# Will this change to a Trainium2 kernel pass its check?

The kernel runs 3 model parts in a row (sana, mpt1b, qwenmoe) on the 8 cores of one Trainium2 chip. It is written with Tile and Bass and kept as a source tree under src/, which a build step joins into one file. The check builds it, runs it in the instruction-level simulator with the race detector on, and compares the outputs with a reference. The source before the change passes.

## The change

~~~diff
--- a/src/schedule.py
+++ b/src/schedule.py
@@ -42,9 +42,9 @@
                 m_ln_in.keep_residual(k, i)
             stream.issue(k, [*m_ups, *m_first[3:4], *m_downs[0:2]])
             mpt_attention(k)
+            mpt_mlp(k)
             m_ln_mid.wait_shared(k, k.nc.sync)
             stream.issue(k, [*m_downs[2:4], *q_first])
-            mpt_mlp(k)
         for t in range(4):
             store_rows(k, 0, t, k.buf[f"y0_{t}"])
         with section(k, "tokens"):
@@ -188,17 +188,16 @@
     m_ln_mid.root(k, 1)
     m_ln_mid.normalize(k, 1)
     m_out.step(k, 2)
-    m_ln_mid.turn(k, 1)
-    pe.warm(k, 12, 5)
-    m_ln_mid.root(k, 2)
-    m_ln_mid.normalize(k, 2)
-    m_ln_mid.turn(k, 2)
-    pe.warm(k, 12, 5)
 def mpt_mlp(k):
     acts.use(k, acts.GELU)
     q_project.load(k)
-    for g in range(2):
-        m_up.step(k, 0, g)
+    pe.warm(k, 12, 5)
+    m_up.step(k, 0, 0)
+    m_ln_mid.turn(k, 1)
+    m_ln_mid.root(k, 2)
+    m_ln_mid.normalize(k, 2)
+    m_up.step(k, 0, 1)
+    m_ln_mid.turn(k, 2)
     for g in range(2):
         m_up.turn(k, 0, g)
     for c in range(4):
~~~

## Review

In what order does src/schedule.py issue streams, attention and the MLP?

~~~text
$ cat -n src/schedule.py | sed -n '1,80p'
1	from contextlib import ExitStack
2	from src.common import acts, consts, exchange, pe, stream
3	from src.common.arena import open_arena, place
4	from src.common.kit import Kit, P
5	from src.common.section import section
6	from src.mpt1b import alibi, attend, qkv
7	from src.mpt1b import config as mpt
8	from src.mpt1b import down as m_down
9	from src.mpt1b import ln_in as m_ln_in
10	from src.mpt1b import ln_mid as m_ln_mid
11	from src.mpt1b import out as m_out
12	from src.mpt1b import plan as m_plan
13	from src.mpt1b import up as m_up
14	from src.qwenmoe import attend as q_attend
15	from src.qwenmoe import keys
16	from src.qwenmoe import out as q_out
17	from src.qwenmoe import plan as q_plan
18	from src.qwenmoe import project as q_project
19	from src.qwenmoe import rows as q_rows
20	from src.sana import down, ln_in, ln_mid, mix, out, plan, project, state, up
21	ROW_SENDS = (1 + 4 * 8) + 3 * 3 + 3
22	SENDS = (1 + 4 * 8) + (3 * 5 + 1) + 4
23	def store_rows(k, out, t, name):
24	    k.nc.sync.dma_start(out=k.outs[out][t * P : (t + 1) * P, :], in_=name.rearrange("p r c -> p (r c)"))
25	def run(tc, ins, outs):
26	    with ExitStack() as stack:
27	        k = Kit(tc, ins, outs)
28	        open_arena(stack, k)
29	        consts.tables(k)
30	        alibi.table(k)
31	        for buffers in (consts.BUFFERS, plan.BUFFERS, m_plan.BUFFERS, m_plan.MLP_BUFFERS, q_plan.EARLY_BUFFERS, q_plan.BUFFERS):
32	            place(k, buffers)
33	        first = plan.loads(k)
34	        m_first, m_ups, m_downs = m_plan.loads(k)
35	        q_keys, q_first, q_last = q_plan.loads(k)
36	        stream.place_loads(k, [*first, *m_first, *q_keys, *m_ups, *m_downs, *q_first, *q_last])
37	        with section(k, "rows"):
38	            sana_loads(k, [*first, *q_keys, *m_first[0:3]])
39	            sana_attention(k)
40	            sana_mlp(k)
41	            for i in range(3):
42	                m_ln_in.keep_residual(k, i)
43	            stream.issue(k, [*m_ups, *m_first[3:4], *m_downs[0:2]])
44	            mpt_attention(k)
45	            m_ln_mid.wait_shared(k, k.nc.sync)
46	            stream.issue(k, [*m_downs[2:4], *q_first])
47	            mpt_mlp(k)
48	        for t in range(4):
49	            store_rows(k, 0, t, k.buf[f"y0_{t}"])
50	        with section(k, "tokens"):
51	            qwen_scores(k, q_last)
52	        store_rows(k, 1, 0, k.buf["m.y1_0"])
53	        with section(k, "decode"):
54	            qwen_mix(k)
55	        for i in (1, 2):
56	            store_rows(k, 1, i, k.buf[f"m.y1_{i}"])
57	        k.nc.sync.dma_start(out=outs[2][:, :], in_=k.buf["q.y2"][:].rearrange("t r c -> t (r c)"))
58	def sana_loads(k, loads):
59	    exchange.open_doors(k)
60	    plan.load_rests(k)
61	    ln_in.load(k, 0, k.nc.scalar)
62	    k.core = k.nc.sync.partition_id()
63	    k.head0 = plan.first_column(k.nc.sync, k.core)
64	    stream.issue(k, loads[0:1])
65	    ln_in.load(k, 1, k.nc.sync)
66	    project.load_head_rows(k)
67	    stream.issue(k, loads[1:2])
68	    consts.load(k)
69	    project.load_column_rows(k)
70	    for t in (2, 3):
71	        ln_in.load(k, t, k.nc.sync)
72	    stream.issue(k, loads[2:3])
73	    out.load(k)
74	    stream.issue(k, loads[3:])
75	def sana_attention(k):
76	    acts.use(k, acts.LOG_EXP)
77	    state.clear(k)
78	    ln_mid.clear(k)
79	    up.clear(k)
80	    ln_in.measure(k, 0)
~~~

Which calls stand around the moved lines in src/schedule.py?

~~~text
$ cat -n src/schedule.py | sed -n '120,199p'
120	    pe.warm(k, 10, 2)
121	    out.step(k, 0)
122	    out.step(k, 1)
123	    ln_mid.root(k, 0)
124	    out.step(k, 2)
125	    ln_mid.normalize(k, 0)
126	    pe.warm(k, 6, 2)
127	    ln_mid.turn(k, 0)
128	    ln_mid.root(k, 1)
129	    ln_mid.normalize(k, 1)
130	    out.step(k, 3)
131	    ln_mid.turn(k, 1)
132	    keys.turn(k, 2)
133	    ln_mid.root(k, 2)
134	    ln_mid.normalize(k, 2)
135	    pe.warm(k, 10, 2)
136	    ln_mid.turn(k, 2)
137	    pe.warm(k, 8, 2)
138	    up.step(k, 0)
139	    ln_mid.root(k, 3)
140	    ln_mid.normalize(k, 3)
141	    ln_mid.turn(k, 3)
142	    up.step(k, 1)
143	    up.turn(k, 0)
144	    keys.turn(k, 3)
145	    up.step(k, 2)
146	    up.turn(k, 1)
147	    keys.turn(k, 4)
148	    up.turn(k, 2)
149	    pe.warm(k, 8, 2)
150	    up.step(k, 3)
151	    keys.turn(k, 5)
152	    up.turn(k, 3)
153	    acts.use(k, acts.LOG_EXP)
154	    pe.warm(k, 8, 2)
155	    down.step(k, 0)
156	    keys.turn(k, 6)
157	    pe.warm(k, 10, 2)
158	    keys.turn(k, 7)
159	    for i in range(1, 4):
160	        down.step(k, i)
161	def mpt_attention(k):
162	    m_ln_in.measure(k, 0)
163	    m_ln_in.normalize(k, 0)
164	    pe.warm(k, 24, 2)
165	    m_ln_in.turn(k, 0)
166	    pe.warm(k, 20, 2)
167	    for i in range(3):
168	        qkv.keys(k, i)
169	        if i < 2:
170	            m_ln_in.measure(k, i + 1)
171	            m_ln_in.normalize(k, i + 1)
172	        if i:
173	            attend.score(k, i - 1)
174	        if i < 2:
175	            m_ln_in.turn(k, i + 1)
176	        qkv.values(k, i)
177	        qkv.turn(k, i)
178	        if i:
179	            attend.mix(k, i - 1)
180	    attend.score(k, 2)
181	    m_out.step(k, 0)
182	    q_rows.send_residual(k)
183	    attend.mix(k, 2)
184	    m_ln_mid.root(k, 0)
185	    m_ln_mid.normalize(k, 0)
186	    m_out.step(k, 1)
187	    m_ln_mid.turn(k, 0)
188	    m_ln_mid.root(k, 1)
189	    m_ln_mid.normalize(k, 1)
190	    m_out.step(k, 2)
191	    m_ln_mid.turn(k, 1)
192	    pe.warm(k, 12, 5)
193	    m_ln_mid.root(k, 2)
194	    m_ln_mid.normalize(k, 2)
195	    m_ln_mid.turn(k, 2)
196	    pe.warm(k, 12, 5)
197	def mpt_mlp(k):
198	    acts.use(k, acts.GELU)
199	    q_project.load(k)
~~~

The hazards so far are arena bytes and activation tables. The diff showed m_ln_mid steps reordered around m_up.step. What do wait_shared, root, normalize and turn of src/mpt1b/ln_mid.py touch?

~~~text
$ cat -n src/mpt1b/ln_mid.py | sed -n '1,17p'
1	from src.common import ln_cols
2	from src.common.exchange import arrival, gather_rows
3	from src.mpt1b.config import COLS, F_MID, G_M
4	NORM = ln_cols.ColumnNorm("mmid", COLS, F_MID, (128, 128), G_M, None)
5	def share(k, i):
6	    ln_cols.share(k, NORM, i, k.buf["m.x1"][:, i, :])
7	def root(k, i):
8	    ln_cols.root(k, NORM, i)
9	def normalize(k, i):
10	    ln_cols.normalize(k, NORM, i, k.buf["m.x1"][:, i, :], k.buf["m.zs"])
11	def turn(k, i):
12	    b = k.buf
13	    ln_cols.turn(k, NORM, i, b["m.zs"], [b["m.h2O"][:, i, 0:128], b["m.h2O"][:, i, 128:256]])
14	    gather_rows(k, b["m.h2T"][:, i].rearrange("p (r g) f -> p r (g f)", g=2), b["m.h2O"][:, i, :], arrival(k, "mh2", i))
15	def wait_shared(k, engine):
16	    for i in range(3):
17	        engine.wait_ge(arrival(k, NORM.tag, i), 16)
~~~

The change puts m_up.step(k, 0, 0) ahead of the second turn. Which rows or columns does src/mpt1b/up.py read in a step?

~~~text
$ cat -n src/mpt1b/up.py | sed -n '1,29p'
1	from src.common.exchange import arrival
2	from src.common.kit import ACT, BF, P
3	from src.common.pe import chain, flip
4	from src.common.stream import filled
5	from src.mpt1b.config import CHUNKS, F_UP, UP
6	def step(k, i, g):
7	    nc, b, n = k.nc, k.buf, UP[i][g]
8	    if g == 0:
9	        nc.tensor.wait_ge(arrival(k, "mh2", i), 16)
10	    if i == 0:
11	        for j in range(4):
12	            nc.tensor.wait_ge(filled(k, f"m.up{j}"), 16)
13	    nc.tensor.wait_ge(k.free[n % 4], n // 4)
14	    pairs = [(b["m.h2T"][:, i, c, :], b[f"m.up{c // 4}"][:, c % 4, 512 * g : 512 * (g + 1)]) for c in range(CHUNKS)]
15	    chain(nc, k.bank[n % 4][:, :], pairs).then_inc(k.full[n % 4], 1)
16	    if i:
17	        m = F_UP[i - 1][g]
18	        nc.scalar.wait_ge(k.full[4 + m % 3], m // 3 + 1)
19	    nc.scalar.wait_ge(k.full[n % 4], n // 4 + 1)
20	    nc.scalar.activation(b["m.hid"][:, g, :], k.bank[n % 4][:, :], ACT.Gelu_apprx_tanh).then_inc(k.free[n % 4], 1)
21	def turn(k, i, g):
22	    nc, b, n, m = k.nc, k.buf, UP[i][g], F_UP[i][g]
23	    bank = k.bank[4 + m % 3][:].bitcast(BF)
24	    nc.tensor.wait_ge(k.free[n % 4], n // 4 + 1)
25	    nc.tensor.wait_ge(k.free[4 + m % 3], m // 3)
26	    flip(nc, bank, [b["m.hid"][:, g, P * j : P * (j + 1)] for j in range(4)], b["ident"]).then_inc(k.full[4 + m % 3], 1)
27	    nc.vector.wait_ge(k.full[4 + m % 3], m // 3 + 1)
28	    out = b["m.hidT"][:, i, 4 * g : 4 * g + 4, :].rearrange("p r f -> p (r f)")
29	    nc.vector.tensor_copy(out, bank[:, 0:512]).then_inc(k.free[4 + m % 3], 1)
~~~

The schedule named m_plan.loads and MLP_BUFFERS as placements. Where does src/mpt1b/plan.py place buffers and weight loads?

~~~text
$ cat -n src/mpt1b/plan.py | sed -n '1,64p'
1	from src.common.kit import BF, F32, P
2	from src.common.stream import narrow
3	from src.mpt1b.config import CHUNKS, COLS, DIM, MID, QK, TILES
4	from src.sana import config as sana
5	CORE = ("core_a", "core_b", "hbm")
6	SHARDS = {
7	    "mpt1b_w_q": (None, CORE), "mpt1b_w_k": (None, CORE), "mpt1b_w_v": (None, CORE), "mpt1b_w_o": (None, CORE),
8	    "mpt1b_g_m": (CORE,), "mpt1b_w_up": (None, CORE), "mpt1b_w_down": (CORE, None), "mpt1b_slope": (CORE,),
9	}
10	BUFFERS = {
11	    "m.h": ("a", 0, (P, TILES, CHUNKS, P), BF),
12	    "m.mixT": ("b", 4608, (P, TILES, CHUNKS, P), BF),
13	    "m.h2T": ("a", 0, (P, TILES, CHUNKS, P), BF),
14	    "m.res": ("keep", 4832, (P, TILES, COLS), BF),
15	    "m.x1": ("keep", 7072, (P, TILES, COLS), F32),
16	    "m.alibi": ("keep", 13120, (P, 2, 384), F32),
17	    "m.slope": ("keep", 16192, (P, 2), BF),
18	    "m.neg": ("keep", 17472, (P, 2), F32),
19	    "mmidst": ("keep", 16224, (P, TILES, 1, 6), F32),
20	    "mmidgot": ("keep", 16320, (P, TILES, 8, 6), F32),
21	    "mlnst": ("keep", 16896, (P, TILES, 4, 6), F32),
22	    "mlnmv": ("keep", 17184, (P, TILES, 2), F32),
23	    "mlntmp": ("keep", 17216, (P, TILES), F32),
24	    "mlnr": ("keep", 17248, (P, TILES), F32),
25	    "mmidmv": ("keep", 17280, (P, TILES, 2), F32),
26	    "mmidtmp": ("keep", 17312, (P, TILES), F32),
27	    "mmidr": ("keep", 17344, (P, TILES), F32),
28	    "m.max": ("keep", 17376, (P, 6), F32),
29	    "m.sum": ("keep", 17408, (P, 6), F32),
30	    "m.inv": ("keep", 17440, (P, 6), F32),
31	    "m.qkT": ("work", 0, (P, 4, TILES * P), BF),
32	    "m.v": ("work", 3072, (P, TILES, COLS), BF),
33	    "m.s": ("work", 4608, (P, 2, 384), F32),
34	    "m.p": ("work", 7680, (P, 2, 384), BF),
35	    "m.pT": ("work", 9216, (P, 2, 384), BF),
36	    "m.mixO": ("work", 10976, (P, TILES, COLS), BF),
37	    "m.zs": ("work", 14048, (P, 2, COLS), BF),
38	    "m.h2O": ("work", 15200, (P, TILES, COLS), BF),
39	    "m.z": ("work", 24736, (P, 2, DIM), BF),
40	    "m.gap": ("work", 24736, (P, 2, 384), F32),
41	    "m.qk": ("work", 32928, (P, 2, 512), BF),
42	}
43	MLP_BUFFERS = {
44	    "m.part": ("b", 0, (P, TILES, DIM), BF),
45	    "m.got": ("work", 24736, (P, 2, 8, COLS), BF),
46	    "m.y1_0": ("a", 0, (P, 8, COLS), BF),
47	    "m.y1_1": ("a", 4096, (P, 8, COLS), BF),
48	    "m.ys": ("work", 12512, (P, TILES, COLS), BF),
49	    "m.hid": ("work", 32928, (P, 2, 512), BF),
50	    "m.hidT": ("work", 16736, (P, TILES, 8, P), BF),
51	    "m.y1_2": ("a", 8192, (P, 8, COLS), BF),
52	}
53	def _chunks(source):
54	    return lambda slot: [(slot[:, :, :], source.rearrange("(c p) n -> p c n", p=P))]
55	def loads(k):
56	    i, square, w = k.ins, (CHUNKS, COLS), k.ins["mpt1b_w_up"]
57	    places = {"v": (10, None), "q": (0, sana.KV + 6), "k": (1, sana.KV + 7), "o": (11, None)}
58	    first = [(f"m.w{n}", narrow(j), square, _chunks(i[f"mpt1b_w_{n}"][:, :]), after) for n, (j, after) in places.items()]
59	    free = (sana.QUERY + 3, sana.OUT + 3, sana.OUT + 3, sana.UP + 3)
60	    up = [(f"m.up{j}", narrow(2 + j), (4, MID), _chunks(w[512 * j : 512 * (j + 1), :]), free[j]) for j in range(4)]
61	    w = i["mpt1b_w_down"]
62	    free = (sana.DOWN + 3, sana.DOWN + 3, QK[2], QK[2])
63	    down = [(f"m.down{j}", narrow((6, 7, 0, 1)[j]), (2, DIM), _chunks(w[COLS * j : COLS * (j + 1), :]), free[j]) for j in range(4)]
64	    return first, up, down
~~~

The m_ln_mid wrapper shows root, normalize and turn resting on src/common/ln_cols.py. Which semaphores, banks and engines do those steps use?

~~~text
$ cat -n src/common/ln_cols.py | sed -n '1,50p'
1	from dataclasses import dataclass
2	from src.common.consts import EPS
3	from src.common.exchange import arrival, gather_rows
4	from src.common.kit import ACT, ALU
5	from src.common.norm import inverse_root_on_pool, stats
6	from src.common.outbox import turn_out
7	@dataclass(frozen=True)
8	class ColumnNorm:
9	    tag: str
10	    cols: int
11	    flips: tuple
12	    blocks: tuple
13	    gain: int
14	    bias: int | None
15	def share(k, s, i, x):
16	    nc, b, sem = k.nc, k.buf, k.sem(s.tag + "_s")
17	    stats(nc, b[s.tag + "st"][:, i], x, s.cols).then_inc(sem, 1)
18	    nc.gpsimd.wait_ge(sem, i + 1)
19	    gather_rows(k, b[s.tag + "got"][:, i], b[s.tag + "st"][:, i, 0, :], arrival(k, s.tag, i))
20	def root(k, s, i):
21	    nc, b, v, mv = k.nc, k.buf, k.sem(s.tag + "_v"), b_of(k, s, "mv")
22	    square = b[s.tag + "tmp"][:, i : i + 1]
23	    nc.vector.wait_ge(arrival(k, s.tag, i), 16)
24	    nc.vector.bn_aggr(mv[:, i, :], b[s.tag + "got"][:, i].rearrange("p r s -> p (r s)")).then_inc(v, 1)
25	    nc.vector.wait_ge(v, 2 * i + 1)
26	    nc.vector.tensor_scalar(square, mv[:, i, 1:2], EPS[0], None, ALU.add).then_inc(v, 1)
27	    nc.gpsimd.wait_ge(v, 2 * i + 2)
28	    inverse_root_on_pool(k, b[s.tag + "r"][:, i : i + 1], square).then_inc(k.sem(s.tag + "_p"), 1)
29	def normalize(k, s, i, x, z):
30	    nc, b, mv = k.nc, k.buf, b_of(k, s, "mv")
31	    nc.vector.wait_ge(k.sem(s.tag + "_p"), i + 1)
32	    if i >= 2:
33	        m = s.flips[i - 2]
34	        nc.vector.wait_ge(k.full[4 + m % 3], m // 3 + 1)
35	    half, inverse = z[:, i % 2, 0 : s.cols], b[s.tag + "r"][:, i : i + 1]
36	    nc.vector.tensor_scalar(half, x, mv[:, i, 0:1], inverse, ALU.subtract, ALU.mult).then_inc(k.sem(s.tag + "_z"), 1)
37	def b_of(k, s, what):
38	    return k.buf[s.tag + what]
39	def turn(k, s, i, z, outs):
40	    nc, b = k.nc, k.buf
41	    m = s.flips[i]
42	    nc.tensor.wait_ge(k.sem(s.tag + "_z"), i + 1)
43	    bank = turn_out(k, m, z[:, i % 2, :], s.blocks)
44	    nc.scalar.wait_ge(k.full[4 + m % 3], m // 3 + 1)
45	    for g, w in enumerate(s.blocks):
46	        gain = b["cols"][0:w, s.gain + g : s.gain + g + 1]
47	        bias = 0.0 if s.bias is None else b["cols"][0:w, s.bias + g : s.bias + g + 1]
48	        last = nc.scalar.activation(outs[g], bank[0:w, 128 * g : 128 * g + 128], ACT.Identity, bias=bias, scale=gain)
49	    last.then_inc(k.free[4 + m % 3], 1)
50	    nc.gpsimd.wait_ge(k.free[4 + m % 3], m // 3 + 1)
~~~

The up and norm steps take counts from configuration. What numbers does src/mpt1b/config.py give to each bank user?

~~~text
$ cat -n src/mpt1b/config.py | sed -n '1,13p'
1	TILES = 3
2	DIM = 2048
3	CHUNKS = 16
4	COLS = 256
5	HEAD = 128
6	SCALE = 0.088388348
7	MID = 1024
8	QK, V, SCORE, ATTEND, OUT = (28, 30, 36), (29, 33, 39), (31, 37, 42), (34, 40, 45), (44, 47, 48)
9	UP = ((49, 50), (55, 56), (69, 71))
10	DOWN = ((51, 52, 53, 54), (61, 64, 65, 68), (72, 74, 75, 76))
11	LN_IN, PROBS, F_MID, F_UP = 36, 45, (51, 52, 53), ((54, 55), (56, 58), (62, 63))
12	TURN, REDUCE, SIDE_END = 2, 5, 8
13	G_A, G_M = 42, 58
~~~

The schedule loads Qwen data inside mpt_mlp, now before the shared wait on sync. What do load and project in src/qwenmoe/project.py issue and wait for?

~~~text
$ cat -n src/qwenmoe/project.py | sed -n '1,47p'
1	from src.common.arena import SIDE
2	from src.common.kit import ALU
3	from src.common.pe import chain
4	from src.common.stream import filled
5	from src.mpt1b.config import REDUCE
6	from src.qwenmoe.config import ANGLE_PARTS, BIAS_PARTS, CHUNKS, COLS, QK, RMS, ROWS, TOKENS, V
7	def load(k):
8	    nc, b, i = k.nc, k.buf, k.ins
9	    for j, name in enumerate("qkv"):
10	        source = i[f"qwenmoe_b_{name}"][:].unsqueeze(0).to_broadcast([TOKENS, COLS])
11	        nc.scalar.dma_start(out=b["q.bias"][:, COLS * j : COLS * (j + 1)], in_=source).then_inc(k.sem("q.bias"), 16)
12	    for name in ("cos", "sin"):
13	        source = i["qwenmoe_" + name][:, :].to_broadcast([TOKENS, 64])
14	        nc.scalar.dma_start(out=b["q." + name][:], in_=source).then_inc(k.sem("q.angles"), 16)
15	def keep_residual(k):
16	    k.nc.sync.wait_ge(k.free[SIDE], REDUCE + 1)
17	    k.nc.sync.dma_start(out=k.buf["q.res"][:], in_=k.buf["m.ys"][1:ROWS:2, 0, :]).then_inc(k.sem("q.res"), 16)
18	def project(k):
19	    nc, b = k.nc, k.buf
20	    nc.tensor.wait_ge(k.free[4 + RMS % 3], RMS // 3 + 1)
21	    for n, names in ((QK, "qk"), (V, "v")):
22	        nc.tensor.wait_ge(k.free[n % 4], n // 4)
23	        for g, name in enumerate(names):
24	            nc.tensor.wait_ge(filled(k, "q.w" + name), 16)
25	            pairs = [(b["q.h"][:, c, :], b["q.w" + name][:, c, :]) for c in range(CHUNKS)]
26	            last = chain(nc, k.bank[n % 4][0:TOKENS, COLS * g : COLS * (g + 1)], pairs)
27	        last.then_inc(k.full[n % 4], 1)
28	    nc.vector.wait_ge(k.sem("q.bias"), 16 * BIAS_PARTS)
29	    nc.vector.wait_ge(k.sem("rms_p"), 1)
30	    for n, out, first in ((QK, b["q.qk"][:].rearrange("t g s e -> t (g s e)"), 0), (V, b["q.v"][:], 2 * COLS)):
31	        width = out.shape[1]
32	        nc.vector.wait_ge(k.full[n % 4], n // 4 + 1)
33	        bias = b["q.bias"][:, first : first + width]
34	        nc.vector.scalar_tensor_tensor(out, k.bank[n % 4][0:TOKENS, 0:width], b["q.root"][:], bias, ALU.mult, ALU.add).then_inc(k.free[n % 4], 1)
35	def rotate(k):
36	    nc, b, v = k.nc, k.buf, k.sem("rot_v")
37	    eight = lambda x: b[x][:].rearrange("t g s e -> t (g s) e")
38	    nc.vector.wait_ge(k.sem("q.angles"), 16 * ANGLE_PARTS)
39	    nc.vector.wait_ge(k.free[QK % 4], QK // 4 + 1)
40	    for out, angle in (("q.c", "q.cos"), ("q.s", "q.sin")):
41	        nc.vector.tensor_tensor(eight(out), eight("q.qk"), b[angle][:].unsqueeze(1).to_broadcast([TOKENS, 8, 64]), op=ALU.mult).then_inc(v, 1)
42	    nc.vector.wait_ge(v, 2)
43	    c, s, rot = b["q.c"], b["q.s"], b["q.rot"]
44	    nc.vector.tensor_tensor(rot[:, :, 0, :], c[:, :, 0, :], s[:, :, 1, :], op=ALU.subtract).then_inc(v, 1)
45	    nc.vector.tensor_tensor(rot[:, :, 1, :], c[:, :, 1, :], s[:, :, 0, :], op=ALU.add).then_inc(v, 1)
46	    nc.vector.wait_ge(v, 4)
47	    nc.vector.tensor_copy(b["q.qb"][:], rot[:, 0:2].rearrange("t g s e -> t (g s e)")).then_inc(v, 1)
~~~

The schedule issues q_first late. Where does src/qwenmoe/plan.py place the buffers and loads, and after which counts?

~~~text
$ cat -n src/qwenmoe/plan.py | sed -n '1,64p'
1	from src.common.kit import BF, F32, P
2	from src.common.stream import TAIL, narrow
3	from src.mpt1b import config as mpt
4	from src.qwenmoe.config import CHUNKS, COLS, EXTRA, PAST, QK, ROWS, TOKENS
5	CORE = ("core_a", "core_b", "hbm")
6	SHARDS = {
7	    "qwenmoe_w_q": (None, CORE), "qwenmoe_w_k": (None, CORE), "qwenmoe_w_v": (None, CORE), "qwenmoe_w_o": (None, CORE),
8	    "qwenmoe_b_q": (CORE,), "qwenmoe_b_k": (CORE,), "qwenmoe_b_v": (CORE,),
9	    "qwenmoe_k_past": (None, CORE, None, None), "qwenmoe_v_past": (None, CORE, None, None),
10	}
11	EARLY_BUFFERS = {
12	    "q.xr": ("ring", TAIL, (TOKENS, 8, COLS), BF),
13	    "q.xs": ("ring", TAIL + 4096, (ROWS, COLS), BF),
14	}
15	BUFFERS = {
16	    "q.parts": ("b", 12288, (P, 2048), BF),
17	    "q.rows": ("work", 8192, (TOKENS, 2048), BF),
18	    "q.sq": ("ring", TAIL, (TOKENS, 2048), BF),
19	    "q.h": ("ring", TAIL + 4608, (P, CHUNKS, TOKENS), BF),
20	    "q.qk": ("keep", 1408, (TOKENS, 4, 2, 64), F32),
21	    "q.v": ("keep", 3456, (TOKENS, COLS), F32),
22	    "q.c": ("keep", 4832, (TOKENS, 4, 2, 64), F32),
23	    "q.s": ("work", 10240, (TOKENS, 4, 2, 64), F32),
24	    "q.rot": ("work", 8192, (TOKENS, 4, 2, 64), F32),
25	    "q.qb": ("keep", 11552, (TOKENS, COLS), BF),
26	    "q.qm": ("work", 22880, (P, 2, TOKENS, TOKENS), BF),
27	    "q.sc": ("a", 12288, (TOKENS, 2, EXTRA), F32),
28	    "q.p": ("a", 14368, (TOKENS, 2, EXTRA), F32),
29	    "q.pb": ("a", 16448, (TOKENS, 2, PAST), BF),
30	    "q.res": ("keep", 12064, (TOKENS, COLS), BF),
31	    "q.ss": ("keep", 12576, (TOKENS, 1), F32),
32	    "q.ms": ("keep", 12608, (TOKENS, 1), F32),
33	    "q.root": ("keep", 12640, (TOKENS, 1), F32),
34	    "q.top": ("keep", 12672, (TOKENS, 2), F32),
35	    "q.sum": ("keep", 12704, (TOKENS, 2), F32),
36	    "q.inv": ("keep", 12736, (TOKENS, 2), F32),
37	    "q.pn": ("keep", 12768, (TOKENS, 2), F32),
38	    "q.bias": ("b", 16384, (TOKENS, 3 * COLS), BF),
39	    "q.cos": ("b", 17920, (TOKENS, 64), BF),
40	    "q.sin": ("b", 18048, (TOKENS, 64), BF),
41	    "q.prod": ("keep", 15168, (TOKENS, 2, 128), F32),
42	    "q.pm": ("work", 0, (P, 4, TOKENS, TOKENS), BF),
43	    "q.mx": ("work", 2048, (TOKENS, COLS), BF),
44	    "q.mixO": ("work", 2560, (P, 32), BF),
45	    "q.ys": ("work", 3136, (TOKENS, COLS), BF),
46	    "q.y2": ("work", 3648, (TOKENS, 8, COLS), BF),
47	    "q.mixT": ("keep", 10144, (P, 8, 32), BF),
48	}
49	def _chunks(source):
50	    return lambda slot: [(slot[:, :, :], source.rearrange("(c p) n -> p c n", p=P))]
51	def _cache(source):
52	    return lambda slot: [(slot[:, :, :], source.rearrange("b h (p s) e -> p (b h) (s e)", p=P))]
53	def _cache_loads(k, which, places, after):
54	    past = k.ins[f"qwenmoe_{which}_past"]
55	    name = which.upper()
56	    return [(f"q.{name}{j}", places[j], (16, 256), _cache(past[8 * j : 8 * j + 8]), after[j]) for j in range(2)]
57	def loads(k):
58	    i, square = k.ins, (CHUNKS, COLS)
59	    keys = _cache_loads(k, "k", (narrow(8), narrow(9)), (None, None))
60	    places = {"q": (narrow(10), mpt.V[2]), "k": (narrow(11), mpt.OUT[2]), "v": (("work", 0), mpt.ATTEND[2] + 1)}
61	    first = [(f"q.w{n}", at, square, _chunks(i[f"qwenmoe_w_{n}"][:, :]), after) for n, (at, after) in places.items()]
62	    values = _cache_loads(k, "v", (("c", 0), ("c", 8192)), (None, None))
63	    last = [("q.wo", narrow(10), square, _chunks(i["qwenmoe_w_o"][:, :]), QK)]
64	    return keys, first, values + last
~~~

The plans place m.mixT at b 4608, 3 x 16 x 128 x 2 = 12288 bytes, ending at 16896, and q.bias at b 16384. q_project.load writes q.bias from scalar. Which engine does src/mpt1b/out.py use after reading tile 2?

~~~text
$ cat -n src/mpt1b/out.py | sed -n '1,19p'
1	from src.common.exchange import arrival
2	from src.common.kit import ALU
3	from src.common.pe import chain
4	from src.common.stream import filled
5	from src.mpt1b import ln_mid
6	from src.mpt1b.config import CHUNKS, COLS, OUT
7	def step(k, i):
8	    nc, b = k.nc, k.buf
9	    n = OUT[i]
10	    nc.tensor.wait_ge(filled(k, "m.wo"), 16)
11	    nc.tensor.wait_ge(arrival(k, "mmix", i), 16)
12	    nc.tensor.wait_ge(k.free[n % 4], n // 4)
13	    acc = k.bank[n % 4][:, 0:COLS]
14	    chain(nc, acc, [(b["m.mixT"][:, i, c, :], b["m.wo"][:, c, :]) for c in range(CHUNKS)]).then_inc(k.full[n % 4], 1)
15	    nc.vector.wait_ge(k.sem(f"m.res{i}"), 16)
16	    nc.vector.wait_ge(k.full[n % 4], n // 4 + 1)
17	    nc.vector.tensor_tensor(b["m.x1"][:, i, :], acc, b["m.res"][:, i, :], op=ALU.add).then_inc(k.free[n % 4], 1)
18	    nc.vector.wait_ge(k.free[n % 4], n // 4 + 1)
19	    ln_mid.share(k, i)
~~~

The plans showed the last 512 bytes of m.mixT, on the TOKENS partitions of q.bias, shared with q.bias. When does src/mpt1b/attend.py fill m.mixT, and does scalar wait on anything there after tile 2?

~~~text
$ cat -n src/mpt1b/attend.py | sed -n '1,63p'
1	from src.common.arena import SIDE
2	from src.common.exchange import arrival, gather_rows
3	from src.common.kit import ACT, ALU, AX, BF, P
4	from src.common.pe import chain, flip
5	from src.mpt1b.config import ATTEND, HEAD, PROBS, SCALE, SCORE, TURN
6	def score(k, i):
7	    nc, b = k.nc, k.buf
8	    v, a, width = k.sem("soft_v"), k.sem("soft_a"), P * (i + 1)
9	    nc.tensor.wait_ge(k.free[SIDE], TURN + i + 1)
10	    for h in range(2):
11	        n = SCORE[i] + h
12	        nc.tensor.wait_ge(k.free[n % 4], n // 4)
13	        q, keys = b["m.qkT"][:, h, P * i : P * (i + 1)], b["m.qkT"][:, 2 + h, 0:width]
14	        nc.tensor.matmul(k.bank[n % 4][:, 0:width], q, keys, start=True, stop=True).then_inc(k.full[n % 4], 1)
15	    if i == 0:
16	        nc.vector.wait_ge(k.sem("alibi"), 3)
17	    for h in range(2):
18	        n, j = SCORE[i] + h, 2 * i + h
19	        s, p, bias = b["m.s"][:, h, 0:width], b["m.p"][:, h, 0:width], b["m.alibi"][:, h, 384 - width : 384]
20	        top, total = b["m.max"][:, j : j + 1], b["m.sum"][:, j : j + 1]
21	        nc.vector.wait_ge(k.full[n % 4], n // 4 + 1)
22	        nc.vector.scalar_tensor_tensor(s, k.bank[n % 4][:, 0:width], SCALE, bias, ALU.mult, ALU.add).then_inc(k.free[n % 4], 1)
23	        nc.vector.wait_ge(k.free[n % 4], n // 4 + 1)
24	        nc.vector.tensor_reduce(top, s, AX.X, ALU.max, negate=True).then_inc(v, 1)
25	        nc.scalar.wait_ge(v, 6 * i + h + 1)
26	        if i:
27	            m = PROBS + j - 2
28	            nc.scalar.wait_ge(k.full[4 + m % 3], m // 3 + 1)
29	        nc.scalar.activation(p, s, ACT.Exp, bias=top, accum_out=total).then_inc(a, 1)
30	    for h in range(2):
31	        j = 2 * i + h
32	        p, inv = b["m.p"][:, h, 0:width], b["m.inv"][:, j : j + 1]
33	        nc.vector.wait_ge(a, j + 1)
34	        nc.vector.reciprocal(inv, b["m.sum"][:, j : j + 1]).then_inc(v, 1)
35	        nc.vector.wait_ge(v, 6 * i + 2 * h + 3)
36	        nc.vector.tensor_scalar(p, p, inv, None, ALU.mult).then_inc(v, 1)
37	def mix(k, i):
38	    nc, b = k.nc, k.buf
39	    width = P * (i + 1)
40	    for h in range(2):
41	        j = 2 * i + h
42	        m, n = PROBS + j, ATTEND[i] + h
43	        bank = k.bank[4 + m % 3][:].bitcast(BF)
44	        nc.tensor.wait_ge(k.sem("soft_v"), 6 * i + 2 * h + 4)
45	        nc.tensor.wait_ge(k.free[4 + m % 3], m // 3)
46	        flip(nc, bank, [b["m.p"][:, h, P * r : P * (r + 1)] for r in range(i + 1)], b["ident"]).then_inc(k.full[4 + m % 3], 1)
47	        nc.scalar.wait_ge(k.full[4 + m % 3], m // 3 + 1)
48	        if i:
49	            before = ATTEND[i - 1] + h
50	            nc.scalar.wait_ge(k.full[before % 4], before // 4 + 1)
51	        nc.scalar.copy(b["m.pT"][:, h, 0:width], bank[:, 0:width]).then_inc(k.free[4 + m % 3], 1)
52	    for h in range(2):
53	        m, n = PROBS + 2 * i + h, ATTEND[i] + h
54	        nc.tensor.wait_ge(k.free[4 + m % 3], m // 3 + 1)
55	        nc.tensor.wait_ge(k.free[n % 4], n // 4)
56	        acc = k.bank[n % 4][:, 0:P]
57	        pairs = [(b["m.v"][:, r, HEAD * h : HEAD * (h + 1)], b["m.pT"][:, h, P * r : P * (r + 1)]) for r in range(i + 1)]
58	        chain(nc, acc, pairs).then_inc(k.full[n % 4], 1)
59	        nc.vector.wait_ge(k.full[n % 4], n // 4 + 1)
60	        nc.vector.tensor_copy(b["m.mixO"][:, i, HEAD * h : HEAD * (h + 1)], acc).then_inc(k.free[n % 4], 1)
61	    for n in (ATTEND[i], ATTEND[i] + 1):
62	        nc.gpsimd.wait_ge(k.free[n % 4], n // 4 + 1)
63	    gather_rows(k, k.buf["m.mixT"][:, i].rearrange("p (r g) f -> p r (g f)", g=2), b["m.mixO"][:, i, :], arrival(k, "mmix", i))
~~~

The tile 2 read in out.py line 14 and the q.bias write in project.py line 11 have no wait between them so far. The norm code calls inverse_root_on_pool and stats. Does either of them in src/common/norm.py use scalar, which would give scalar a further wait?

~~~text
$ cat -n src/common/norm.py | sed -n '1,12p'
1	from src.common.kit import ACT, ALU
2	def stats(nc, out, rows, width):
3	    for c in range(rows.shape[1] // width):
4	        last = nc.vector.bn_stats(out[:, c, :], rows[:, c * width : (c + 1) * width])
5	    return last
6	def inverse_root(nc, out, scratch, var, eps, sem, count):
7	    nc.scalar.activation(scratch, var, ACT.Ln, bias=eps).then_inc(sem, 1)
8	    nc.scalar.wait_ge(sem, count + 1)
9	    nc.scalar.activation(out, scratch, ACT.Exp, scale=-0.5).then_inc(sem, 1)
10	def inverse_root_on_pool(k, out, square):
11	    half = k.buf["eps"][0 : square.shape[0], 2:3]
12	    return k.nc.gpsimd.tensor_tensor(out, square, half, op=ALU.pow)
~~~

The last lines show stats on vector and inverse_root_on_pool on gpsimd, so root and normalize give scalar no wait. Will the run report the unordered q.bias write?

## Verdict

1. On tensor, ACC numbers 49, 50 still follow 48 (config.py 8-9); flips 51, 52, 53, 54, 55 keep their order. Gpsimd keeps turn 1, root 2, turn 2. Of the mh2 arrivals m_up.step(0, 0) waits for tile 0 alone, sent at the end of turn 0; its other tensor waits are for the m.up loads and the bank (up.py 10-13). No cycle of waits shows.
2. normalize(2) still waits for flip 51 (ln_cols.py 32-34). Identity under the GELU table set was not settled; it is weighed as a small open risk.
3. The main hazard is memory: m.mixT is b 4608 + 12288 = 16896; q.bias starts at b 16384 (plan.py 12; qwenmoe/plan.py 38). They share 512 bytes in each partition that q.bias uses, chunks 14 and 15 of tile 2.
4. Before, q_project.load on scalar followed turns 1 and 2. Their scalar waits (ln_cols.py 44) are for flips that tensor makes after the m_out.step(2) chain, the reader of tile 2 (out.py 14).
5. Now scalar's last wait before load is for flip 51 of turn 0, which tensor makes before that chain. m_out.step(2) uses tensor and vector, with gpsimd in share; root and normalize are vector and gpsimd.
6. So the q.bias DMA is ordered with neither the remote write of tile 2 (attend.py 63) nor its read. A data race is likely.

Forecast: data race.

## The check

~~~text
tile_stack_sana_mpt1b_qwenmoe.py: 42 modules, 1622 lines
E   concourse.bass_interp.WorkerRaceCondition: Worker process crashed during simulation: 2 (exit code 1), 3 (exit code 1), 4 (exit code 1), 7 (exit code 1), 8 (exit code 1)
E   Worker 2 raised bass_rust.RaceCondition: Multi-core race on timed_kernel/q.bias_204: prior op issued by core 7, current op issued by core 1 (detected on core 1)
E   WRITE(timed_kernel/q.bias_204) without proper synchronization with prior op WRITE(timed_kernel/m.mixT_142) that updates got.mmix2 to 8, but this WRITE only waited on got.mmix2 >= 0. The current op is SDMA packets on HWDGE queue of Activation (qActDynamicHW) engines 0,1,2,3,4,5,6,7,8,9,10,11,12,13,14,15 (#18 on engine 0).
E   Prior Instruction I-2277 :  PL RemoteDMABroadcastHostgenTriggerAnt wait:S[free2]>=12 out=[dt.bfloat16@timed_kernel/m.mixT_142_set+4096:[[6144, 128], [1, 2048]]] in=[dt.bfloat16@timed_kernel/m.mixO_166_set+512:[[768, 128], [1, 256]]] contiguous_bytes=512 remote_sem=195 remote_sem_name=got.mmix2 local_sem_update=SyncUpdate(sync_type='semaphore', id=119, ant_name='sent', update_mode='sem-add-imm', update_value=16, update_reg=None) src_stride_d=0 src_stride_i=262144 src_stride_j=0 dst_stride_s=512 dst_stride_i=262144 dst_stride_j=0 dim_i=128 dim_j=1 dst_shared=False cce=0 cce_dtype=0 replica_group_size=8 port_peer_only=False  layer=timed_kernel
E   Current Instruction I-2356 : ACT DMACopy out=[dt.bfloat16@timed_kernel/q.bias_204_set:[[768, 16], [1, 256]]] in=[dt.bfloat16@qwenmoe_b_q_set:[[0, 16], [1, 256]]] queue=qActDynamicHW mode=Copy oob_is_err=True cce_op=AluOpType.bypass single_packet=False ant_dge_precooked=True  update:S[q.bias]+=16 layer=timed_kernel
E   Prior WRITE AP: PhysicalAccessPattern(ap=[[6144, 128], [1, 256]], offset=5888, dtype=dt.bfloat16, dynamic_ap_info=None, memref='timed_kernel/m.mixT_142', memsetref='timed_kernel/m.mixT_142_set', shape_register=None, bass_ap=None)
E   Current WRITE AP: PhysicalAccessPattern(ap=[[768, 16], [1, 256]], offset=0, dtype=dt.bfloat16, dynamic_ap_info=None, memref='timed_kernel/q.bias_204', memsetref='timed_kernel/q.bias_204_set', shape_register=None, bass_ap=None)
E   Shadow view of prior WRITE:628
E   Shadow view of current WRITE:1388
E   Prior Instruction Traceback:
E     File "test_sim_stack_sana_mpt1b_qwenmoe.py", line 1161, in test_tile_stack_sana_mpt1b_qwenmoe
E       _rtest()
E     File "test_sim_stack_sana_mpt1b_qwenmoe.py", line 867, in test_tile_stack_sana_mpt1b_qwenmoe
E       _ret = tile_stack_sana_mpt1b_qwenmoe_kernel(tc, ins, outs)
E     File "src/main.py:8, in tile_stack_sana_mpt1b_qwenmoe_kernel
E       schedule__run(tc, ins, outs)
E     File "src/schedule.py:44, in schedule__run
E       schedule__mpt_attention(k)
E     File "src/schedule.py:183, in schedule__mpt_attention
E       mpt1b_attend__mix(k, 2)
E     File "src/mpt1b/attend.py:63, in mpt1b_attend__mix
E       common_exchange__gather_rows(k, k.buf["m.mixT"][:, i].rearrange("p (r g) f -> p r (g f)", g=2), b["m.mixO"][:, i, :], common_exchange__arrival(k, "mmix", i))
E     File "src/common/exchange.py:11, in common_exchange__gather_rows
E       common_exchange___send(k, dst, src, sem, repeat="R p f -> S p R f")
E     File "src/common/exchange.py:9, in common_exchange___send
E       return k.nc.gpsimd.remote_dma_broadcast_einops(dst, src, remote_sem=sem, local_sem=k.sem("sent"), **pattern)
E     File "concourse/bass.py", line 830, in remote_dma_broadcast_einops
E   Current Instruction Traceback:
E     File "test_sim_stack_sana_mpt1b_qwenmoe.py", line 1161, in test_tile_stack_sana_mpt1b_qwenmoe
E       _rtest()
E     File "test_sim_stack_sana_mpt1b_qwenmoe.py", line 867, in test_tile_stack_sana_mpt1b_qwenmoe
E       _ret = tile_stack_sana_mpt1b_qwenmoe_kernel(tc, ins, outs)
E     File "src/main.py:8, in tile_stack_sana_mpt1b_qwenmoe_kernel
E       schedule__run(tc, ins, outs)
E     File "src/schedule.py:45, in schedule__run
E       schedule__mpt_mlp(k)
E     File "src/schedule.py:193, in schedule__mpt_mlp
E       qwenmoe_project__load(k)
E     File "src/qwenmoe/project.py:11, in qwenmoe_project__load
E       nc.scalar.dma_start(out=b["q.bias"][:, qwenmoe_config__COLS * j : qwenmoe_config__COLS * (j + 1)], in_=source).then_inc(k.sem("q.bias"), 16)
E   caused by RuntimeError: in instruction I-2356: OpDebugInfo(OpDebugInfoData { op_name: None, tensorizer_id: None, filename: Some("tile_stack_sana_mpt1b_qwenmoe.py"), lineno: Some(1011), bass_funcname: Some("qwenmoe_project__load"), kernel_name: Some("test_tile_stack_sana_mpt1b_qwenmoe:timed_kernel"), 
E   (The other workers' errors are in this exception's `raised`, and on stderr.)
1 failed
~~~

## Finding the cause

The message names the q.bias write on Activation against the remote write of m.mixT tile 2, which answers the question: the race was reported. One risk stays open for a repair: turns 1 and 2 use Identity under the GELU set. Which lines of src/ switch tables or use Identity?

~~~text
$ grep -rnE 'acts\.use|ACT\.Identity|ln_mid\.turn' src
src/schedule.py:76:    acts.use(k, acts.LOG_EXP)
src/schedule.py:117:    acts.use(k, acts.GELU)
src/schedule.py:127:    ln_mid.turn(k, 0)
src/schedule.py:131:    ln_mid.turn(k, 1)
src/schedule.py:136:    ln_mid.turn(k, 2)
src/schedule.py:141:    ln_mid.turn(k, 3)
src/schedule.py:153:    acts.use(k, acts.LOG_EXP)
src/schedule.py:187:    m_ln_mid.turn(k, 0)
src/schedule.py:192:    acts.use(k, acts.GELU)
src/schedule.py:196:    m_ln_mid.turn(k, 1)
src/schedule.py:200:    m_ln_mid.turn(k, 2)
src/schedule.py:225:    acts.use(k, acts.LOG_EXP)
src/schedule.py:236:    acts.use(k, acts.GELU)
src/common/ln_rows.py:48:                last = nc.scalar.activation(out, source, ACT.Identity, bias=0.0 if bias is None else bias, scale=gain)
src/common/ln_cols.py:48:        last = nc.scalar.activation(outs[g], bank[0:w, 128 * g : 128 * g + 128], ACT.Identity, bias=bias, scale=gain)
~~~

The race output did not show whether the GELU set holds Identity. Where does the library name this set?

~~~text
$ grep -rnE 'gelu_apprx_tanh_and_others|def preload_act_table_set|every.*table set|all.*table sets' lib/concourse
(library or docs, not printed)
~~~

The grep shows that the base's own sana turns use Identity after acts.use GELU at line 117, so that use has a precedent that passed. Would a q_project.load placed behind turn 1 be ordered after m.mixT tile 2, with the early m_up.step kept?

The message names the WRITE of q.bias by the Activation DMA (project.py line 11, called from schedule.py line 193) against the remote WRITE of m.mixT tile 2 (attend.py line 63), with got.mmix2 waited only to 0. The two tensors share b bytes 16384 to 16896, since m.mixT ends at 4608 + 12288. Only the tensor queue waits for mmix 2, in m_out.step(2) (out.py line 11). Before the change scalar inherited that wait ahead of the load through the flip of turn 1 (ln_cols.py line 44), which tensor makes after the chain of m_out.step(2). The change moved turns 1 and 2 behind q_project.load, so scalar's last wait before the DMA is for the flip of turn 0, made before that chain.

~~~diff
--- a/src/schedule.py
+++ b/src/schedule.py
@@ -190,10 +190,10 @@
     m_out.step(k, 2)
 def mpt_mlp(k):
     acts.use(k, acts.GELU)
-    q_project.load(k)
     pe.warm(k, 12, 5)
     m_up.step(k, 0, 0)
     m_ln_mid.turn(k, 1)
+    q_project.load(k)
     m_ln_mid.root(k, 2)
     m_ln_mid.normalize(k, 2)
     m_up.step(k, 0, 1)
~~~

The check likely passes. Scalar waits for the flip of turn 1 before the q.bias DMA, and tensor makes that flip after its wait for got.mmix2 and its read of tile 2. The first consumer of q.bias still waits for its own semaphore, and no new wait closes a cycle.

~~~text
tile_stack_sana_mpt1b_qwenmoe.py: 42 modules, 1622 lines
Relative error of output 0 in the simulator: 2.831e-03
Relative error of output 1 in the simulator: 4.248e-03
Relative error of output 2 in the simulator: 5.190e-03
1 passed
~~~

The fix was run again with one part left out at a time (lines of the changed kernel):
- src/schedule.py:193: needed; without it: E   concourse.bass_interp.WorkerRaceCondition: Worker process crashed during simulation: 1 (exit code 1), 2 (exit code 1), 5 (exit code 1), 6 (exit code 1), 7 (exit code 1), 8 (exit code 1)
- src/schedule.py:197: needed; without it: E   concourse.bass_interp.DeadlockException: Deadlock detected!

## Why

In src/schedule.py the change left q_project.load behind turn 0 of m_ln_mid but ahead of turns 1 and 2. Its first DMA on the Activation queue writes q.bias, which shares bytes 16384 to 16896 of region b with tile 2 of m.mixT. Tensor waits for got.mmix2 in m_out.step(2), and before that DMA scalar waited for no tensor work that follows it; the check raised RaceCondition. The patch put the load behind both m_up.step(k, 0, 0) and turn 1, and the check passed. Scalar waits in each for tensor work that follows m_out.step(2), and the runs do not isolate which wait suffices. The load into q.bias failed where scalar had last waited for the flip of turn 0, and held where it had first waited for the flip of turn 1.

Read before the verdict: src/schedule.py:1-80, src/schedule.py:120-199, src/mpt1b/ln_mid.py:1-17, src/mpt1b/up.py:1-29, src/mpt1b/plan.py:1-64, src/common/ln_cols.py:1-50, src/mpt1b/config.py:1-13, src/qwenmoe/project.py:1-47, src/qwenmoe/plan.py:1-64, src/mpt1b/out.py:1-19, src/mpt1b/attend.py:1-63, src/common/norm.py:1-12.
